# Will this change to a Trainium2 kernel pass its check?

The kernel runs 3 model parts in a row (nemotron, olmoe, olmo) on the 8 cores of one Trainium2 chip. It is written with Tile and Bass and kept as a source tree under src/, which a build step joins into one file. The check builds it, runs it in the instruction-level simulator with the race detector on, and compares the outputs with a reference. The source before the change passes.

## The change

~~~diff
--- a/src/common/stream.py
+++ b/src/common/stream.py
@@ -1,19 +1,18 @@
 from collections import deque
 from dataclasses import dataclass
-from concourse import mybir
 from src.common.arena import USABLE
 from src.common.types import BF16, BYTES, P
-RING = 8
-PIECE = 2**19
-SYNC = mybir.DependencyInfo(mybir.DependencyClass.Sync, mybir.DependencyReason.DATA)
+RING = 5
+PIECE = 2**18
 class Weights:
-    def __init__(self, name, step, run):
-        self.name, self.step, self.run, self.tiles, self.bytes = name, step, run, [], []
+    def __init__(self, name, step, runs, run):
+        self.name, self.step, self.runs, self.run, self.tiles, self.bytes = name, step, runs, run, [], []
     def __call__(self, j, at, n=P):
         r, d = divmod(at, self.run)
         assert d + n <= self.run
-        assert j // self.step < len(self.tiles), f"chunk {j} of {self.name} is not loaded"
-        return self.tiles[j // self.step][:, r, j % self.step, d : d + n]
+        i = j // self.step * self.runs + r
+        assert i < len(self.tiles), f"chunk {j} of {self.name} is not loaded"
+        return self.tiles[i][:, j % self.step, d : d + n]
 @dataclass
 class Piece:
     weights: Weights
@@ -24,20 +23,18 @@
         self.tc, self.nc, self.arena = tc, tc.nc, arena
         self.waiting, self.live = deque(), {}
         self.ring = deque(tc.alloc_semaphore(f"stream{i}") for i in range(RING))
-        self.budget, self.arrival = 0, None
-    def load(self, name, src, shape, run=None, step=None):
+    def load(self, name, src, shape, run=None):
         run = run or shape[2]
-        assert shape[2] % run == 0
-        whole = shape[1] if src is None else max(1, PIECE // (shape[2] * BYTES[BF16] * P))
-        step = step or min(shape[1], whole)
-        w = self.live[name] = Weights(name, step, run)
+        step = shape[1] if src is None else min(shape[1], max(1, PIECE // (run * BYTES[BF16] * P)))
+        w = self.live[name] = Weights(name, step, shape[2] // run, run)
         for a in range(0, shape[1], step):
-            n = min(step, shape[1] - a)
-            self.waiting.append(Piece(w, src[:, a : a + n] if src is not None else None, (P, shape[2] // run, n, run)))
+            b = min(a + step, shape[1])
+            for r in range(0, shape[2], run):
+                self.waiting.append(Piece(w, None if src is None else src[:, a:b, r : r + run], (P, b - a, run)))
     def pump(self):
-        while self.waiting and self.budget > 0:
+        while self.waiting:
             w, shape = self.waiting[0].weights, self.waiting[0].shape
-            n = shape[1] * shape[2] * shape[3] * BYTES[BF16]
+            n = shape[1] * shape[2] * BYTES[BF16]
             lo = self.arena.bytes.take(n, self.arena.floor, USABLE)
             if lo is None:
                 return
@@ -45,20 +42,10 @@
             w.tiles.append(self.arena.raw(shape, BF16, lo, f"{w.name}_{len(w.tiles)}"))
             src = self.waiting.popleft().src
             if src is not None:
-                self.budget -= n * P
-                self._start(w.tiles[-1], src, shape[1], shape[3])
-    def _start(self, t, src, runs, run):
-        sem = self.ring[0]
-        self.ring.rotate(-1)
-        with self.tc.tile_critical(name="load", done={(sem, 16 * runs): [t]}) as section:
-            for r in range(runs):
-                self.nc.sync.dma_start(out=t[:, r], in_=src[:, :, run * r : run * (r + 1)]).then_inc(sem, 16)
-        if self.arrival is not None:
-            self.tc.add_manual_dep(section, self.arrival.ins.name, SYNC, reason="the exchange goes first")
-            self.arrival = None
-    def gate(self, megabytes, arrival=None):
-        self.budget, self.arrival = megabytes * 1e6, arrival
-        self.pump()
+                sem = self.ring[0]
+                self.ring.rotate(-1)
+                with self.tc.tile_critical(name="load", done={(sem, 16): [w.tiles[-1]]}):
+                    self.nc.sync.dma_start(out=w.tiles[-1][:], in_=src).then_inc(sem, 16)
     def done(self, *names):
         for name in names:
             for lo, hi in self.live.pop(name).bytes:
--- a/src/nemotron/plan.py
+++ b/src/nemotron/plan.py
@@ -67,8 +67,8 @@
     s, ins = p.stream, p.ins
     up = ins["nemotron_w_up"][:, :].rearrange("(j p) n -> p j n", p=P)
     for k in range(0, c.CH, UP_STEP):
-        s.load(f"n_wup{k // UP_STEP}", up[:, k : k + UP_STEP, :], (P, UP_STEP, c.FF), run=384, step=UP_STEP)
+        s.load(f"n_wup{k // UP_STEP}", up[:, k : k + UP_STEP, :], (P, UP_STEP, c.FF))
     down = ins["nemotron_w_down"][:, :].rearrange("(j p) n -> p j n", p=P)
     for k in (2, 0, 1):
-        s.load(f"n_wdn{k}", down[:, 3 * k : 3 * k + 3], (P, 3, c.D), run=512, step=3)
+        s.load(f"n_wdn{k}", down[:, 3 * k : 3 * k + 3], (P, 3, c.D), run=1024)
 
--- a/src/olmo/cache.py
+++ b/src/olmo/cache.py
@@ -5,7 +5,7 @@
 def turn_keys(p, banks):
     nc, a, w = p.nc, p.arena, p.stream
     n = c.GROUP * c.HEADS
-    kT = w["o_kT"].tiles[0][:, 0]
+    kT = w["o_kT"].tiles[0]
     for g in range(GROUPS):
         raw = w[f"o_k{g}"]
         for k in range(0, n, 4):
--- a/src/olmo/plan.py
+++ b/src/olmo/plan.py
@@ -52,8 +52,8 @@
     for n in ("gate", "up"):
         w = ins[f"olmo_w_{n}"][:, :].rearrange("(j p) n -> p j n", p=P)
         for k in range(4):
-            s.load(f"o_{n}{k}", w[:, 4 * k : 4 * k + 4], (P, 4, c.FF), run=512, step=4)
+            s.load(f"o_{n}{k}", w[:, 4 * k : 4 * k + 4], (P, 4, c.FF))
     w = ins["olmo_w_down"][:, :].rearrange("(j p) n -> p j n", p=P)
     for k in range(4):
-        s.load(f"o_down{k}", w[:, 2 * k : 2 * k + 2], (P, 2, c.D), run=512, step=2)
+        s.load(f"o_down{k}", w[:, 2 * k : 2 * k + 2], (P, 2, c.D), run=1024)
 
--- a/src/olmoe/plan.py
+++ b/src/olmoe/plan.py
@@ -56,8 +56,8 @@
 def up_loads(p, e):
     for n in ("gate", "up"):
         w = p.ins[f"olmoe_w_{n}"][e].rearrange("(j p) f -> p j f", p=P)
-        p.stream.load(f"e_{n}{e}", w, (P, c.CH, c.FF), step=4)
+        p.stream.load(f"e_{n}{e}", w, (P, c.CH, c.FF))
 def down_loads(p, e):
     w = p.ins["olmoe_w_down"][e].rearrange("(k p) n -> p k n", p=P)
-    p.stream.load(f"e_down{e}", w, (P, c.FT, c.D), run=1024, step=c.FT)
+    p.stream.load(f"e_down{e}", w, (P, c.FT, c.D), run=1024)
 
--- a/src/schedule.py
+++ b/src/schedule.py
@@ -50,10 +50,6 @@
     for g in range(cache.GROUPS):
         o_plan.cache_load(p, "v", g)
     o_plan.rest_loads(p)
-WINDOWS = {"start": 999.0}
-def window(p, name):
-    if name in WINDOWS:
-        p.stream.gate(WINDOWS[name], p.exchange.arrived.get(name))
 def run_some(units, n):
     for _ in range(n):
         next(units, None)
@@ -63,7 +59,7 @@
 LN_EXP = "natural_log_exp_and_others"
 def nemotron(p):
     n_prenorm.load(p)
-    window(p, "start")
+    p.stream.pump()
     p.exchange.open("n_mixallA", "n_mixallB", "n_ugallA", "n_stallA", "n_ugallB", "n_stallB")
     consts.build(p.nc, p.arena)
     n_prenorm.load_late(p)
@@ -112,7 +108,6 @@
     p.gains.build(p, 7)
     n_prenorm.gains_behind(p)
     n_out.run(p, NA, (0, 1, 2))
-    window(p, "n_ugallA")
     e_prenorm.constants(p, (7, 3))
     constants.run(p, 7)
     warm.run(p, 6, 7)
@@ -128,11 +123,9 @@
     run_all(up)
     n_ffn.release(p, "up")
     n_ffn.down_fast(p, NA, (3, 4, 5, 6, 7, 2))
-    window(p, "n_recvA")
     down = n_ffn.down_slow(p, NB, (4, 5))
     run_some(down, 4)
     n_handover.run(p, NA, 3)
-    window(p, "x1A")
     run_all(down)
     n_ffn.release(p, "down")
     n_ffn.send(p, NB)
@@ -144,7 +137,6 @@
     p.stream.done("e_wq", "e_wk", "e_wv")
     e_prenorm.statistics(p, E, 2)
     e_qkv.send_sums(p, E, qk, 3)
-    window(p, "e_stallA")
     e_qkv.rotate(p, E, v, 4)
     n_handover.run(p, NB, 5)
     p.filler.add(n_handover.output(p, NA, (6, 7)))
@@ -154,12 +146,10 @@
     e_attention.weights(p, E)
     p.filler.run(1)
     e_attention.mix(p, E, (1, 3))
-    window(p, "e_mixallA")
     p.filler.run(2)
     p.filler.add(n_handover.output(p, NB, (6, 7)))
     warm.run(p, 10, 5)
     e_out.run(p, E, (0, 2))
-    window(p, "e_ugallA")
     p.stream.done("e_wo")
     p.filler.run(4)
     warm.run(p, 10, 5)
@@ -173,23 +163,19 @@
         experts.hidden(p, E, e, both)
     p.nc.scalar.preload_act_table_set(LN_EXP)
     experts.down(p, E, (4, 5, 6, 7))
-    window(p, "e_recvA")
     p.stream.done(*(f"e_down{e}" for e in range(4)))
 def olmo(p):
     p.filler.add(cache.turn_keys(p, (0, 1, 2)))
     p.filler.run(6)
     e_handover.run(p, E, 3)
-    window(p, "x2A")
     p.filler.run(8)
     o_qkv.run(p)
     p.filler.finish()
     o_attention.scores(p)
     o_attention.softmax(p)
     o_attention.mix(p)
-    window(p, "o_mixall")
     run_all(e_handover.output(p, (4, 5)))
     o_out.run(p)
-    window(p, "o_yall")
     p.nc.scalar.preload_act_table(ACT.Silu)
     o_ffn.up(p)
     p.nc.scalar.preload_act_table_set(LN_EXP)
~~~

## Review

The diff rewrites src/common/stream.py: the ring shrinks from 8 to 5 semaphores, PIECE halves to 2**18 bytes, and the budget gate goes. The question here is how done, the ring and the rest of the class read around the hunks.

~~~text
$ cat -n src/common/stream.py | sed -n '1,80p'
1	from collections import deque
2	from dataclasses import dataclass
3	from concourse import mybir
4	from src.common.arena import USABLE
5	from src.common.types import BF16, BYTES, P
6	RING = 8
7	PIECE = 2**19
8	SYNC = mybir.DependencyInfo(mybir.DependencyClass.Sync, mybir.DependencyReason.DATA)
9	class Weights:
10	    def __init__(self, name, step, run):
11	        self.name, self.step, self.run, self.tiles, self.bytes = name, step, run, [], []
12	    def __call__(self, j, at, n=P):
13	        r, d = divmod(at, self.run)
14	        assert d + n <= self.run
15	        assert j // self.step < len(self.tiles), f"chunk {j} of {self.name} is not loaded"
16	        return self.tiles[j // self.step][:, r, j % self.step, d : d + n]
17	@dataclass
18	class Piece:
19	    weights: Weights
20	    src: object
21	    shape: tuple
22	class Stream:
23	    def __init__(self, tc, arena):
24	        self.tc, self.nc, self.arena = tc, tc.nc, arena
25	        self.waiting, self.live = deque(), {}
26	        self.ring = deque(tc.alloc_semaphore(f"stream{i}") for i in range(RING))
27	        self.budget, self.arrival = 0, None
28	    def load(self, name, src, shape, run=None, step=None):
29	        run = run or shape[2]
30	        assert shape[2] % run == 0
31	        whole = shape[1] if src is None else max(1, PIECE // (shape[2] * BYTES[BF16] * P))
32	        step = step or min(shape[1], whole)
33	        w = self.live[name] = Weights(name, step, run)
34	        for a in range(0, shape[1], step):
35	            n = min(step, shape[1] - a)
36	            self.waiting.append(Piece(w, src[:, a : a + n] if src is not None else None, (P, shape[2] // run, n, run)))
37	    def pump(self):
38	        while self.waiting and self.budget > 0:
39	            w, shape = self.waiting[0].weights, self.waiting[0].shape
40	            n = shape[1] * shape[2] * shape[3] * BYTES[BF16]
41	            lo = self.arena.bytes.take(n, self.arena.floor, USABLE)
42	            if lo is None:
43	                return
44	            w.bytes.append((lo, lo + n))
45	            w.tiles.append(self.arena.raw(shape, BF16, lo, f"{w.name}_{len(w.tiles)}"))
46	            src = self.waiting.popleft().src
47	            if src is not None:
48	                self.budget -= n * P
49	                self._start(w.tiles[-1], src, shape[1], shape[3])
50	    def _start(self, t, src, runs, run):
51	        sem = self.ring[0]
52	        self.ring.rotate(-1)
53	        with self.tc.tile_critical(name="load", done={(sem, 16 * runs): [t]}) as section:
54	            for r in range(runs):
55	                self.nc.sync.dma_start(out=t[:, r], in_=src[:, :, run * r : run * (r + 1)]).then_inc(sem, 16)
56	        if self.arrival is not None:
57	            self.tc.add_manual_dep(section, self.arrival.ins.name, SYNC, reason="the exchange goes first")
58	            self.arrival = None
59	    def gate(self, megabytes, arrival=None):
60	        self.budget, self.arrival = megabytes * 1e6, arrival
61	        self.pump()
62	    def done(self, *names):
63	        for name in names:
64	            for lo, hi in self.live.pop(name).bytes:
65	                self.arena.bytes.give(lo, hi)
66	        self.pump()
67	    def __getitem__(self, name):
68	        return self.live[name]
~~~

Lines 62-66 give byte ranges back and pump at once, and ring semaphores rotate per piece. The hunks change piece layout and timing, so the question is who else uses tiles, gate, window, semaphores or stream.load and done.

~~~text
$ grep -rnE '\.tiles|\.gate\(|window|WINDOWS|alloc_semaphore|stream\.done|\.load\(|s\.load|stream\.pump|arrived|\.floor|tile_critical|\.live|PIECE|RING' src
src/nemotron/plan.py:64:            s.load(f"n_w{n}{k}", w[:, 2 * k : 2 * k + 2], (P, 2, 2 * cols), run=2 * cols)
src/nemotron/plan.py:65:    s.load("n_wo", ins["nemotron_w_o"][:, :].rearrange("(j p) n -> p j n", p=P), (P, c.CH, c.COLS))
src/nemotron/plan.py:70:        s.load(f"n_wup{k // UP_STEP}", up[:, k : k + UP_STEP, :], (P, UP_STEP, c.FF), run=384, step=UP_STEP)
src/nemotron/plan.py:73:        s.load(f"n_wdn{k}", down[:, 3 * k : 3 * k + 3], (P, 3, c.D), run=512, step=3)
src/nemotron/ffn.py:86:    p.stream.done(*names)
src/nemotron/qkv.py:37:    p.stream.done(*(f"n_w{n}{k}" for k in range(PARTS) for n in "qkv"))
src/nemotron/prenorm.py:17:    rope.load(p, ins["nemotron_cos"], ins["nemotron_sin"], c.T, c.ROPE_HALF, a["n_rope"][:])
src/schedule.py:53:WINDOWS = {"start": 999.0}
src/schedule.py:54:def window(p, name):
src/schedule.py:55:    if name in WINDOWS:
src/schedule.py:56:        p.stream.gate(WINDOWS[name], p.exchange.arrived.get(name))
src/schedule.py:65:    n_prenorm.load(p)
src/schedule.py:66:    window(p, "start")
src/schedule.py:70:    p.gains.load(p)
src/schedule.py:71:    e_prenorm.load(p)
src/schedule.py:72:    constants.load(p)
src/schedule.py:79:    outs_a, qkv_a = n_qkv.tiles(p, NA, (0, 1))
src/schedule.py:95:    outs_b, qkv_b = n_qkv.tiles(p, NB, (2,))
src/schedule.py:115:    window(p, "n_ugallA")
src/schedule.py:120:    p.stream.done("n_wo")
src/schedule.py:131:    window(p, "n_recvA")
src/schedule.py:135:    window(p, "x1A")
src/schedule.py:144:    p.stream.done("e_wq", "e_wk", "e_wv")
src/schedule.py:147:    window(p, "e_stallA")
src/schedule.py:157:    window(p, "e_mixallA")
src/schedule.py:162:    window(p, "e_ugallA")
src/schedule.py:163:    p.stream.done("e_wo")
src/schedule.py:169:        p.stream.done(f"e_gate{e}", f"e_up{e}")
src/schedule.py:176:    window(p, "e_recvA")
src/schedule.py:177:    p.stream.done(*(f"e_down{e}" for e in range(4)))
src/schedule.py:182:    window(p, "x2A")
src/schedule.py:189:    window(p, "o_mixall")
src/schedule.py:192:    window(p, "o_yall")
src/schedule.py:209:            arena.floor, arena.peak = FLOOR[layer.__name__.split("__")[-1]], 0
src/schedule.py:213:            print("peak", layer.__name__, arena.peak, "of", arena.floor, "left", sum(b - a for a, b, _ in arena.bytes.free if a < arena.floor))
src/common/arena.py:50:        self.bytes, self.floor, self.peak = Bytes(USABLE), 0, 0
src/common/arena.py:51:        self.tiles, self.at, self.gone, self.count = {}, {}, set(), 0
src/common/arena.py:53:        if name not in self.tiles:
src/common/arena.py:56:            at = self.bytes.take(b.nbytes, 0, self.floor, tight=True)
src/common/arena.py:57:            assert at is not None, f"no room for {name} ({b.nbytes} bytes) below {self.floor}; {self.largest()}"
(72 lines in all)
~~~

The diff removes the window calls from src/schedule.py and puts one pump in nemotron. The question is in what order the units, the release and the pump stand there.

~~~text
$ cat -n src/schedule.py | sed -n '30,109p'
30	from src.olmoe.config import ALL_TOKENS as E
31	from src.olmoe import experts
32	from src.olmoe import handover as e_handover
33	from src.olmoe import out_proj as e_out
34	from src.olmoe import plan as e_plan
35	from src.olmoe import prenorm as e_prenorm
36	from src.olmoe import qkv as e_qkv
37	FLOOR = {"nemotron": 60 * 1024, "olmoe": 60 * 1024, "olmo": 32 * 1024}
38	def loads(p):
39	    n_plan.attention_loads(p)
40	    n_plan.ffn_loads(p)
41	    e_plan.attention_loads(p)
42	    for e in range(4):
43	        e_plan.up_loads(p, e)
44	    for e in range(4):
45	        e_plan.down_loads(p, e)
46	    o_plan.turned_keys(p)
47	    for g in range(cache.GROUPS):
48	        o_plan.cache_load(p, "k", g)
49	    o_plan.qkv_loads(p)
50	    for g in range(cache.GROUPS):
51	        o_plan.cache_load(p, "v", g)
52	    o_plan.rest_loads(p)
53	WINDOWS = {"start": 999.0}
54	def window(p, name):
55	    if name in WINDOWS:
56	        p.stream.gate(WINDOWS[name], p.exchange.arrived.get(name))
57	def run_some(units, n):
58	    for _ in range(n):
59	        next(units, None)
60	def run_all(units):
61	    for _ in units:
62	        pass
63	LN_EXP = "natural_log_exp_and_others"
64	def nemotron(p):
65	    n_prenorm.load(p)
66	    window(p, "start")
67	    p.exchange.open("n_mixallA", "n_mixallB", "n_ugallA", "n_stallA", "n_ugallB", "n_stallB")
68	    consts.build(p.nc, p.arena)
69	    n_prenorm.load_late(p)
70	    p.gains.load(p)
71	    e_prenorm.load(p)
72	    constants.load(p)
73	    warm.run(p, 34, 7)
74	    n_prenorm.normalize_top(p)
75	    n_prenorm.gains(p, 3)
76	    n_prenorm.sums_low(p)
77	    n_prenorm.normalize_low(p)
78	    turn = n_prenorm.turn(p, NA, (4, 5, 6))
79	    outs_a, qkv_a = n_qkv.tiles(p, NA, (0, 1))
80	    multiply = n_qkv.multiply(p, NA, outs_a)
81	    run_some(turn, 2)
82	    for _ in range(2):
83	        run_some(multiply, n_prenorm.PER)
84	        run_some(turn, 1)
85	    run_all(turn)
86	    turn = n_prenorm.turn(p, NB, (4, 5, 6))
87	    for _ in range(2):
88	        run_some(turn, 2)
89	        run_some(multiply, n_prenorm.PER)
90	    run_all(multiply)
91	    run_all(turn)
92	    n_prenorm.tables(p, 7)
93	    n_qkv.evacuate(p, NA, qkv_a, 3)
94	    n_qkv.rotate(p, NA, (3,))
95	    outs_b, qkv_b = n_qkv.tiles(p, NB, (2,))
96	    multiply = n_qkv.multiply(p, NB, outs_b)
97	    run_some(multiply, 12)
98	    n_attention.scores(p, 0, (4,))
99	    n_attention.weights(p, 0)
100	    run_all(multiply)
101	    n_qkv.release(p)
102	    n_attention.mix(p, NA, 0, (5, 6))
103	    n_attention.send(p, NA)
104	    n_qkv.evacuate(p, NB, qkv_b, 3)
105	    n_qkv.rotate(p, NB, (3,))
106	    n_attention.scores(p, 1, (4, 5))
107	    n_prenorm.own_slice(p, (0, 7))
108	    n_attention.weights(p, 1)
109	    warm.run(p, 6, 7)
~~~

The pump takes bytes from arena.bytes above arena.floor and maps them with arena.raw. The question is how src/common/arena.py, imported by the stream, places those bytes and whether raw tiles get any wait on earlier users of the same memory.

~~~text
$ cat -n src/common/arena.py | sed -n '1,80p'
1	from dataclasses import dataclass
2	from src.common.types import BANK, BYTES
3	USABLE = 207 * 1024
4	@dataclass(frozen=True)
5	class Buf:
6	    name: str
7	    shape: tuple
8	    dtype: object
9	    @property
10	    def nbytes(self):
11	        n = BYTES[self.dtype]
12	        for d in self.shape[1:]:
13	            n *= d
14	        return -(-n // 32) * 32
15	class Bytes:
16	    def __init__(self, size):
17	        self.free, self.clock = [(0, size, 0)], 0
18	    def take(self, n, lo, hi, tight=False):
19	        holes = []
20	        for a, b, t in self.free:
21	            a, b = max(a, lo), min(b, hi)
22	            if a < b and holes and holes[-1][-1][1] == a:
23	                holes[-1].append((a, b, t))
24	            elif a < b:
25	                holes.append([(a, b, t)])
26	        best = None
27	        for hole in holes:
28	            size = hole[-1][1] - hole[0][0]
29	            for i, (start, _, _) in enumerate(hole):
30	                if hole[-1][1] < start + n:
31	                    break
32	                since = max(t for a, _, t in hole[i:] if a < start + n)
33	                rank = (size, since) if tight else (since,)
34	                if best is None or rank < best[0]:
35	                    best = (rank, start)
36	        if best is None:
37	            return None
38	        a0, b0 = best[1], best[1] + n
39	        self.free = sorted(x for a, b, t in self.free for x in ((a, min(b, a0), t), (max(a, b0), b, t)) if x[0] < x[1])
40	        return a0
41	    def give(self, lo, hi):
42	        self.clock += 1
43	        self.free = sorted([*self.free, (lo, hi, self.clock)])
44	class Arena:
45	    def __init__(self, tc, stack, bufs):
46	        self.bufs = {b.name: b for b in bufs}
47	        assert len(self.bufs) == len(bufs), "two buffers of one name"
48	        self.pool = stack.enter_context(tc.sbuf_pool(name="arena", bufs=1))
49	        self.banks = stack.enter_context(tc.psum_pool(name="banks", bufs=1))
50	        self.bytes, self.floor, self.peak = Bytes(USABLE), 0, 0
51	        self.tiles, self.at, self.gone, self.count = {}, {}, set(), 0
52	    def __getitem__(self, name):
53	        if name not in self.tiles:
54	            assert name not in self.gone, f"{name} was given back"
55	            b = self.bufs[name]
56	            at = self.bytes.take(b.nbytes, 0, self.floor, tight=True)
57	            assert at is not None, f"no room for {name} ({b.nbytes} bytes) below {self.floor}; {self.largest()}"
58	            self.at[name], self.peak = at, max(self.peak, at + b.nbytes)
59	            self.tiles[name] = self.raw(b.shape, b.dtype, at, name)
60	        return self.tiles[name]
61	    def largest(self):
62	        return sorted(((self.bufs[n].nbytes, n) for n in self.at), reverse=True)[:14]
63	    def release(self, *names):
64	        for name in names:
65	            del self.tiles[name]
66	            at = self.at.pop(name)
67	            self.bytes.give(at, at + self.bufs[name].nbytes)
68	            self.gone.add(name)
69	    def raw(self, shape, dtype, offset, name):
70	        return self.pool.tile(list(shape), dtype, name=name, offset=offset)
71	    def psum(self, bank, shape, dtype, name="ps"):
72	        assert 0 <= bank < 8
73	        self.count += 1
74	        return self.banks.tile(list(shape), dtype, name=f"{name}_{self.count}", offset=bank * BANK)
~~~

src/common/arena.py places raw tiles in one pool by explicit offset, so waits on earlier users come from the library if at all. The question is how tile_critical with done tracks a semaphore shared by several transfers in flight.

~~~text
$ grep -rnE 'tile_critical|done=|\bdone\b|critical' lib/concourse
(library or docs, not printed)
~~~

The ring holds 5 semaphores after the change, and a transfer reuses the one of the fifth before it. The question is what the chip pages say about semaphores shared by transfers in flight.

~~~text
$ grep -rnE 'tile_critical|done=|in flight|FIFO|outstanding|same semaphore|semaphore race|race detector|in order' docs
(library or docs, not printed)
~~~

The stub lib/concourse/tile_rust.pyi at lines 849-854 has tile_critical with done, and docs/SKILL.md at line 168 points to the Tile page on critical sections. The question is what that page states on done, on semaphore reuse and on order.

~~~text
$ grep -rnE 'done=|`done`|Critical sections|own semaphore|reuse.*semaphore|semaphore.*reuse|earlier DMA on it|earlier DMAs' docs
(library or docs, not printed)
~~~

The same stub lines 849-854 declare the section that the stream opens for each piece. The question is what their documentation says on the counts in done and on waits before the section.

~~~text
$ cat -n lib/concourse/tile_rust.pyi | sed -n '845,922p'
(library or docs, not printed)
~~~

The stub lines give done in the signature alone; docs/trainium-docs/programming-models/02-tile.md describes its counts and waits in lines 140-160, and 05-dma-engines.md line 152 warns of two transfers in flight on one semaphore. The hazards are an early ring wait, slots given again, a crossing of runs and a blocked sync queue. What orders sections on one semaphore?

~~~text
$ cat -n docs/trainium-docs/programming-models/02-tile.md | sed -n '132,180p'
(library or docs, not printed)
~~~

For sections with done=, line 157 of that page holds back an increment on a listed semaphore until the section before has reached its full count there (line 174 excepts increments from other cores), and line 153 orders each instruction of such a body behind prior work on whatever tensors it touches. Do runs of 1024 divide the widths?

~~~text
$ grep -rnE '^ *(D|FF|CH|FT|COLS|UP_STEP|GROUP|GROUPS|PARTS|HEADS|HD|T|S|CACHE|P|KEYS|DEPTH|[A-Z_]*COLS|[A-Z_]*HEADS|HEAD|HEAD_DIM)(,| =).*|^[A-Z, ]+ = .*(D|FF|CH|COLS).*|[sm]\.load\("|[sm]\.load\(f"|w = .*\.load\(' src
src/nemotron/config.py:2:T = 192
src/nemotron/config.py:4:D = 3072
src/nemotron/config.py:5:CH = D // 128
src/nemotron/config.py:6:HEADS = 3
src/nemotron/config.py:7:HD = 128
src/nemotron/config.py:8:COLS = D // 8
src/nemotron/config.py:9:TILES = COLS // 128
src/nemotron/config.py:10:FF = 9216 // 8
src/nemotron/config.py:11:FT = FF // 128
src/nemotron/config.py:26:GAINS = [("nemotron_g_m", COLS), ("nemotron_b_m", COLS)]
src/nemotron/plan.py:55:PARTS = 6
src/nemotron/plan.py:56:STEP = c.CH // PARTS
src/nemotron/plan.py:57:UP_STEP = 3
src/nemotron/plan.py:64:            s.load(f"n_w{n}{k}", w[:, 2 * k : 2 * k + 2], (P, 2, 2 * cols), run=2 * cols)
src/nemotron/plan.py:65:    s.load("n_wo", ins["nemotron_w_o"][:, :].rearrange("(j p) n -> p j n", p=P), (P, c.CH, c.COLS))
src/nemotron/plan.py:70:        s.load(f"n_wup{k // UP_STEP}", up[:, k : k + UP_STEP, :], (P, UP_STEP, c.FF), run=384, step=UP_STEP)
src/nemotron/plan.py:73:        s.load(f"n_wdn{k}", down[:, 3 * k : 3 * k + 3], (P, 3, c.D), run=512, step=3)
src/common/stream.py:8:SYNC = mybir.DependencyInfo(mybir.DependencyClass.Sync, mybir.DependencyReason.DATA)
src/common/exchange.py:2:GROUPS = [list(range(CORES))]
src/common/types.py:8:P = 128
src/build.py:15:FUNCS = (ast.FunctionDef, ast.AsyncFunctionDef, ast.Lambda)
src/build.py:16:COMPS = (ast.ListComp, ast.SetComp, ast.DictComp, ast.GeneratorExp)
src/olmoe/handover.py:4:PARTS = (("A", 0, c.NEXT), ("B", c.NEXT, c.T))
src/olmoe/config.py:2:T = 128
src/olmoe/config.py:3:D = 2048
src/olmoe/config.py:4:CH = D // 128
src/olmoe/config.py:5:HEADS = 2
src/olmoe/config.py:6:COLS = D // 8
src/olmoe/config.py:7:TILES = COLS // 128
src/olmoe/config.py:9:FF = 512
src/olmoe/config.py:10:FT = FF // 128
src/olmoe/config.py:15:GAINS = [("olmoe_g_a", D), ("olmoe_g_qn", COLS), ("olmoe_g_kn", COLS), ("olmoe_g_m", COLS)]
src/olmoe/plan.py:55:        p.stream.load(f"e_w{n}", w, (P, c.CH, c.COLS))
src/olmoe/plan.py:59:        p.stream.load(f"e_{n}{e}", w, (P, c.CH, c.FF), step=4)
src/olmoe/plan.py:62:    p.stream.load(f"e_down{e}", w, (P, c.FT, c.D), run=1024, step=c.FT)
src/olmo/config.py:2:D = 2048
src/olmo/config.py:3:CH = D // 128
src/olmo/config.py:4:HEADS = 2
src/olmo/config.py:5:HD = 128
src/olmo/config.py:6:PAIRS = HEADS * B
(53 lines in all)
~~~

D is 3072 and 2048, so a run of 1024 divides both; FF of nemotron is 1152, so its pieces hold one chunk. The q loads of src/nemotron/plan.py line 64 drop to one chunk per piece too; k and v, with runs of 256, keep two. Does src/nemotron/qkv.py, whose release stands at line 101 of the schedule, finish its reads first?

~~~text
$ cat -n src/nemotron/qkv.py | sed -n '1,62p'
1	from src.common import matmul, rope
2	from src.common.types import ACT, BF16, F32, P
3	from src.nemotron import config as c
4	from src.nemotron.plan import PARTS, STEP
5	def weights(p, j):
6	    w, k, d = p.stream, j // STEP, j % STEP
7	    a, b = divmod(d, 2)
8	    return [w[f"n_wq{k}"](a, c.COLS * b + P * i) for i in range(c.HEADS)] + [w[f"n_w{n}{k}"](a, c.HD * b) for n in "kv"]
9	def tiles(p, lane, banks):
10	    n = c.HEADS + 2
11	    per = min(n, 512 // lane.n)
12	    ps = [p.arena.psum(bank, (P, min(per, n - per * k), lane.n), F32, "qkv") for k, bank in enumerate(banks)]
13	    return [[t[:, i] for i in range(t.shape[1])] for t in ps], ps
14	def multiply(p, lane, outs):
15	    h = p.arena[lane("n_h")]
16	    for j in range(c.CH):
17	        matmul.wide(p.nc, outs, ((t, h[:, j]) for t in weights(p, j)), j == 0, j == c.CH - 1)
18	        yield
19	    p.arena.release(lane("n_h"))
20	def evacuate(p, lane, ps, bank):
21	    nc, a, n = p.nc, p.arena, lane.n
22	    flat = [t[:, i] for t in ps for i in range(t.shape[1])]
23	    nc.vector.tensor_copy(a["n_qk"][:, :2, lane.cols], ps[0][:, :2])
24	    nc.scalar.activation(a["n_qk"][:, 2:, lane.cols], ps[0][:, 2 : c.HEADS + 1], ACT.Copy)
25	    nc.scalar.activation(a[lane("n_vT")][:], flat[-1], ACT.Copy)
26	    v = a.psum(bank, (n, P), BF16, "v")
27	    nc.tensor.transpose(v[:], a[lane("n_vT")][:], a["ident"][:])
28	    nc.scalar.activation(a[f"n_v{c.BLOCKS.index(lane.blocks[0])}"][:], v[:], ACT.Copy)
29	    a.release(lane("n_vT"))
30	def rotate(p, lane, banks):
31	    a, at = p.arena, lane.cols
32	    x = a["n_qk"][0:64, :, at]
33	    rope.turn(p, x, x, c.HEADS + 1, lane.n, c.ROPE_HALF, a["n_cos"][:, at], a["n_sin"][:, at], a["n_turn"][:, :, at], banks)
34	    if lane is c.B:
35	        a.release("n_turn", "n_cos", "n_sin")
36	def release(p):
37	    p.stream.done(*(f"n_w{n}{k}" for k in range(PARTS) for n in "qkv"))
~~~

The diff edits kT in src/olmo/cache.py to a whole tiles[0], which is right only for one tile. The question is how src/olmo loads o_kT.

~~~text
$ grep -rnE 'load\(|kT|raw|w\[|\.done|stream|run=|tiles\[' src/olmo
src/olmo/constants.py:2:def load(p):
src/olmo/constants.py:9:    raw = a["o_rc"]
src/olmo/constants.py:12:        nc.tensor.matmul(ps[:, k : k + 1], raw[:, P * k : P * (k + 1)], a["ones"][:1, :1], start=True, stop=True)
src/olmo/plan.py:8:    Buf("o_raw", (P, 6, c.B), F32),
src/olmo/plan.py:40:def cache_load(p, what, g):
src/olmo/plan.py:42:    p.stream.load(f"o_{what}{g}", src, (P, c.GROUP * c.HEADS, 2 * P))
src/olmo/plan.py:44:    p.stream.load("o_kT", None, (P, c.PAIRS, 2 * P))
src/olmo/plan.py:48:        p.stream.load(f"o_w{n}", w, (P, c.CH, c.COLS))
src/olmo/plan.py:50:    s, ins = p.stream, p.ins
src/olmo/plan.py:51:    s.load("o_wo", ins["olmo_w_o"][:, :].rearrange("(j p) n -> p j n", p=P), (P, c.CH, c.COLS))
src/olmo/plan.py:55:            s.load(f"o_{n}{k}", w[:, 4 * k : 4 * k + 4], (P, 4, c.FF), run=512, step=4)
src/olmo/plan.py:58:        s.load(f"o_down{k}", w[:, 2 * k : 2 * k + 2], (P, 2, c.D), run=512, step=2)
src/olmo/attention.py:9:    ps, kT = a.psum(3, (P, 2, c.PAIRS), F32, "sT"), p.stream["o_kT"]
src/olmo/attention.py:14:                nc.tensor.matmul(ps[:, part, j : j + 1], kT(cached(h, b)[2], P * part), a["o_qk"][:, 0, j : j + 1], start=True, stop=True)
src/olmo/attention.py:15:    p.stream.done("o_kT")
src/olmo/attention.py:49:    nc.vector.tensor_tensor(a["o_pn"][:], b[:], a["o_raw"][:, 4:6].rearrange("p h b -> p (h b)"), ALU.mult)
src/olmo/attention.py:50:    a.release("o_s", "o_sm", "o_p", "o_raw")
src/olmo/attention.py:52:    nc, a, w = p.nc, p.arena, p.stream
src/olmo/attention.py:59:                v = w[f"o_v{g}"](k, P * part)
src/olmo/attention.py:61:    w.done(*(f"o_v{g}" for g in range(c.B // c.GROUP)))
src/olmo/ffn.py:5:    nc, a, w = p.nc, p.arena, p.stream
src/olmo/ffn.py:11:            matmul.chain(nc, ps[:, f], ((w[f"o_{n}{j // 4}"](j % 4, P * f), x[:, j]) for j in range(c.CH)))
src/olmo/ffn.py:12:        w.done(*(f"o_{n}{i}" for i in range(4)))
src/olmo/ffn.py:18:    nc, a, w = p.nc, p.arena, p.stream
src/olmo/ffn.py:26:            matmul.chain(nc, ps[:, i], ((w[f"o_down{j // 2}"](j % 2, at), a["o_hid"][:, j]) for j in range(c.FT)))
src/olmo/ffn.py:28:    w.done(*(f"o_down{i}" for i in range(4)))
src/olmo/cache.py:6:    nc, a, w = p.nc, p.arena, p.stream
src/olmo/cache.py:8:    kT = w["o_kT"].tiles[0][:, 0]
src/olmo/cache.py:10:        raw = w[f"o_k{g}"]
src/olmo/cache.py:12:            ps = a.psum(banks[(k // 4) % len(banks)], (P, 4, 2, P), BF16, "kT")
src/olmo/cache.py:15:                    nc.tensor.transpose(ps[:, d, part], raw(k + d, P * part), a["ident"][:])
src/olmo/cache.py:16:            matmul.copy_out(nc, k // 4, kT[:, n * g + k : n * g + k + 4], ps[:].rearrange("p d c s -> p d (c s)"))
src/olmo/cache.py:19:        w.done(f"o_k{g}")
src/olmo/out_proj.py:5:    nc, a, w = p.nc, p.arena, p.stream
src/olmo/out_proj.py:9:        matmul.chain(nc, ps[:, i], ((w["o_wo"](j, P * i), mix[:, j]) for j in range(c.CH)))
src/olmo/out_proj.py:10:    w.done("o_wo")
src/olmo/qkv.py:5:    nc, a, w = p.nc, p.arena, p.stream
src/olmo/qkv.py:9:        tile, at = w["o_w" + "qkv"[i // 2]], P * (i % 2)
src/olmo/qkv.py:11:    w.done("o_wq", "o_wk", "o_wv")
src/olmo/qkv.py:12:    raw = a["o_raw"]
(43 lines in all)
~~~

src/nemotron/qkv.py lines 6-8 read inside runs of 768 columns for q and 256 for k and v, and line 101 of the schedule releases after line 100 has run all multiplies. In src/olmo, o_kT is one load without source, so one tile. Placement in fragmented memory stays open.

## Verdict

1. The change cuts loads into pieces of one run each, with one transfer and one ring semaphore of 5 per piece that has a source, and replaces the start gate by one pump.
2. Semaphore reuse: for a semaphore listed in done=, the Tile page, line 157, holds back this core's increments until the section before has reached its full count. Each section lists 16 and adds 16, so a fifth-later transfer cannot meet an early wait.
3. Overwrite: src/common/stream.py lines 62-66 give bytes and pump at once. Line 153 of the page covers earlier work on the tensors that the transfer accesses; it does not name other tiles on the same bytes. In src/schedule.py, lines 97 and 100 trace both parts of the B multiply before the release at 101, so its reads are traced before the bytes are given.
4. Indexing: pieces are queued chunk group first, run second, matching i = j // step * runs + r. D is 3072 or 2048, multiples of 1024. The o_kT load has no source and no run, so tiles[0] is the whole tensor.
5. Blocked queue: at line 101 the wait is for multiplies traced earlier. Releases in src/olmo/ffn.py and src/olmo/attention.py follow the reads printed above them. A cycle is unlikely; other instructions on the sync queue were not read.
6. Windows: the table names start alone, with 999 megabytes, so the other calls did nothing.
7. Open and weightiest: smaller pieces change holes, so o_kT or a late piece might not be placed before its reader. Those sizes were not worked through; it likely fits.

Forecast: passes.

## The check

~~~text
tile_stack_nemotron_olmoe_olmo.py: 42 modules, 1596 lines
Relative error of output 0 in the simulator: 5.199e-03
Relative error of output 1 in the simulator: 5.935e-03
Relative error of output 2 in the simulator: 7.795e-03
1 passed
~~~

## What the pass rests on

The check passed, with errors of 5.2e-03 to 7.8e-03. Part of the argument was that releases follow the last read of a tile. The question is what the Tile page says of a tile read after its slot went to another tile at an offset.

~~~text
$ grep -rnE 'offset=|tile slot|deadlock|after its release|last (use|access|read)|released' docs/trainium-docs/programming-models/02-tile.md
(library or docs, not printed)
~~~

The changed src/schedule.py lacks the four lines of WINDOWS and window and the window calls after the first, so its lines moved. The question is where the B multiply and the release of the QKV weights now stand.

~~~text
$ cat -n src/schedule.py | sed -n '84,126p'
84	        run_some(turn, 2)
85	        run_some(multiply, n_prenorm.PER)
86	    run_all(multiply)
87	    run_all(turn)
88	    n_prenorm.tables(p, 7)
89	    n_qkv.evacuate(p, NA, qkv_a, 3)
90	    n_qkv.rotate(p, NA, (3,))
91	    outs_b, qkv_b = n_qkv.tiles(p, NB, (2,))
92	    multiply = n_qkv.multiply(p, NB, outs_b)
93	    run_some(multiply, 12)
94	    n_attention.scores(p, 0, (4,))
95	    n_attention.weights(p, 0)
96	    run_all(multiply)
97	    n_qkv.release(p)
98	    n_attention.mix(p, NA, 0, (5, 6))
99	    n_attention.send(p, NA)
100	    n_qkv.evacuate(p, NB, qkv_b, 3)
101	    n_qkv.rotate(p, NB, (3,))
102	    n_attention.scores(p, 1, (4, 5))
103	    n_prenorm.own_slice(p, (0, 7))
104	    n_attention.weights(p, 1)
105	    warm.run(p, 6, 7)
106	    n_attention.mix(p, NB, 1, (4, 5, 6))
107	    n_attention.send(p, NB)
108	    p.gains.build(p, 7)
109	    n_prenorm.gains_behind(p)
110	    n_out.run(p, NA, (0, 1, 2))
111	    e_prenorm.constants(p, (7, 3))
112	    constants.run(p, 7)
113	    warm.run(p, 6, 7)
114	    n_out.run(p, NB, (4, 5, 6))
115	    p.stream.done("n_wo")
116	    for lane in (NA, NB):
117	        n_handover.unshift(p, lane)
118	    p.exchange.open("n_recvA", "x1A", "n_recvB", "x1B", "e_stallA", "e_mixallA", "e_ugallA", "e_st2allA")
119	    tiles = n_ffn.up_fast(p, NA, (0, 1, 2), 3)
120	    n_ffn.hidden_fast(p, NA, tiles)
121	    up = n_ffn.up_slow(p, NB, (0, 1))
122	    n_ffn.statistics(p, NB, 3)
123	    run_all(up)
124	    n_ffn.release(p, "up")
125	    n_ffn.down_fast(p, NA, (3, 4, 5, 6, 7, 2))
126	    down = n_ffn.down_slow(p, NB, (4, 5))
~~~

For tiles placed with offset=, docs/trainium-docs/programming-models/02-tile.md line 48 puts the first write to a tile behind the last use of the tiles written before it on its bytes; in src/schedule.py the B multiply is now at lines 93 and 96 and the release at line 97. Does the page say what becomes of a last use traced after that write?

~~~text
$ cat -n docs/trainium-docs/programming-models/02-tile.md | sed -n '46,68p'
(library or docs, not printed)
~~~

Line 48 gives that order for tiles with offset=, and lines 62-63 name refusals for some overlaps, but they do not settle a last use traced later. The order new in this change is that of runs inside chunk groups. Does the check fail when only that order is turned round?

The changed stream queues the runs of one chunk group next to each other, and Weights finds its tile by i = j // step * runs + r. Loads with several chunk groups and several runs, such as n_wdn with 3 chunks and 3 runs of 1024 columns and e_down with 4 chunks and 2 runs, rely on this match. With the groups queued inside the runs, the pieces keep their sizes and number, each transfer still with a count of 16, though a piece may draw another ring semaphore; but the index picks, for some lookups, tiles of other rows and columns, so matmuls should multiply by misplaced weights and the outputs should be wrong.

~~~diff
--- a/src/common/stream.py
+++ b/src/common/stream.py
@@ -27,9 +27,9 @@
         run = run or shape[2]
         step = shape[1] if src is None else min(shape[1], max(1, PIECE // (run * BYTES[BF16] * P)))
         w = self.live[name] = Weights(name, step, shape[2] // run, run)
-        for a in range(0, shape[1], step):
-            b = min(a + step, shape[1])
-            for r in range(0, shape[2], run):
+        for r in range(0, shape[2], run):
+            for a in range(0, shape[1], step):
+                b = min(a + step, shape[1])
                 self.waiting.append(Piece(w, None if src is None else src[:, a:b, r : r + run], (P, b - a, run)))
     def pump(self):
         while self.waiting:
~~~

The build should accept the kernel with no race reported, and the comparison should fail with wrong values: finite outputs with relative errors far above 7.8e-03.

~~~text
tile_stack_nemotron_olmoe_olmo.py: 42 modules, 1596 lines
Relative error of output 0 in the simulator: 8.149e-01
Relative error of output 1 in the simulator: 8.365e-01
Relative error of output 2 in the simulator: 8.758e-01
E   AssertionError: relative error 8.148509e-01 > 2e-2 in output 0
E   assert 0.8148508615039481 < 0.02
1 failed
~~~

## Why

In the changed src/common/stream.py, load queues one piece per chunk group and run, with the runs of a group side by side. pump appends the tiles in that order, and Weights picks tile j // step * runs + r, so each lookup meets the rows and columns it names. The broken run reversed the nesting of the two loops: the kernel built, but output 0 had a relative error of 0.815 against 5.199e-03 in the passing run. That bears out the match of order and index. The runs do not isolate the ring of five semaphores, the reuse of released bytes or the placement of the pieces. Outputs held where the order in which load queued the tiles matched the index in Weights, and failed where it did not.

Read before the verdict: src/common/stream.py:1-80, src/schedule.py:30-109, src/common/arena.py:1-80, lib/concourse/tile_rust.pyi:845-922, docs/trainium-docs/programming-models/02-tile.md:132-180, src/nemotron/qkv.py:1-62.
